# Will this change to a Trainium2 kernel pass its check?

The kernel runs 3 model parts in a row (lintf, moonenc, read2) on the 8 cores of one Trainium2 chip. It is written with Tile and Bass and kept as a source tree under src/, which a build step joins into one file. The check builds it, runs it in the instruction-level simulator with the race detector on, and compares the outputs with a reference. The source before the change passes.

## The change

~~~diff
--- a/src/moonenc/config.py
+++ b/src/moonenc/config.py
@@ -6,8 +6,9 @@
 ON_ACT = (1, 4)
 GAIN, VEC = 32, 32
 ROW = 64
-PE_A, AC_A, DV_A, PO_A = 5, 5, 12, 3
+PE_A, AC_A, DV_A, PO_A = 5, 4, 12, 3
 PE_B, AC_B, DV_B = 4, 1, 5
-PE_C, AC_C, DV_C, PO_C = 9, 8, 7, 5
-SECOND = (7, 0)
+PE_C, AC_C, DV_C, PO_C = 11, 7, 7, 5
+HALF = 208
+PROJ, SECOND = (1, 3), ((7, 4), (0, 1))
 
--- a/src/moonenc/mlp.py
+++ b/src/moonenc/mlp.py
@@ -17,14 +17,17 @@
     pool.tensor_tensor(lo[:], M.x[:], hi[:], OP.subtract).then_inc(T.poC, 1)
 def opened(K, n):
     K.pe.wait_ge(K.mm.poC, 3 + 2 * n)
-    return [(K.c.ident[: C.OWN, : C.OWN], x[:]) for x in K.m.xs[2 * n : 2 * n + 2]]
+    return [(K.c.ident[: C.OWN, : C.OWN], x) for x in K.m.xs[2 * n : 2 * n + 2]]
+def halves(K, pair):
+    return [(slice(n * C.HALF, (n + 1) * C.HALF), banks.bank(K.pairs, k)[: C.OWN, : C.HALF]) for n, k in enumerate(pair)]
 def merge(K, l, meanwhile):
     pe, act, dve, M, T = K.pe, K.act, K.dve, K.m, K.mm
     pe0, ac0, dv0 = l * C.PE_C, l * C.AC_C, l * C.DV_C
-    acc = banks.bank(K.pairs, 1)[: C.OWN, : C.D]
-    if l == 0:
-        pe.wait_ge(K.lm.y, 1)
-    mm.chain(pe, acc, [(K.c.ident[: C.OWN, : C.OWN], M.x0)] if l == 0 else opened(K, 1), stop=False)
+    sums = halves(K, C.PROJ)
+    pe.wait_ge(K.lm.y, 3 if l else 1)
+    opening = opened(K, 1) if l else [(K.c.ident[: C.OWN, : C.OWN], M.x0)]
+    for at, acc in sums:
+        mm.chain(pe, acc, [(one, x[:, at]) for one, x in opening], stop=False)
     pe.wait_ge(T.land_mix[l], 16)
     x = M.mixA[:].rearrange("p s e -> p (s e)").rearrange("p (c b) -> p b c", b=4)
     for n in range(2):
@@ -40,16 +43,18 @@
     wait_load(K, f"wo{l}")
     pe.wait_ge(T.dvC, dv0 + 1)
     pe.wait_ge(T.acC, ac0 + 1)
-    mm.chain(pe, acc, [(M.mT[:, b, :], M.w["o"][:, b, :]) for b in range(C.KB)], start=False).then_inc(T.peC, 1)
-    dve.wait_ge(T.peC, pe0 + 3)
-    norm.moments(dve, M.st, acc, C.D).then_inc(T.dvC, 1)
-    act.wait_ge(T.dvC, dv0 + 2)
-    act.activation(M.x[:], acc, AF.Copy).then_inc(T.acC, 1)
+    for n, (at, acc) in enumerate(sums):
+        mm.chain(pe, acc, [(M.mT[:, b, :], M.w["o"][:, b, at]) for b in range(C.KB)], start=False).then_inc(T.peC, 1)
+        dve.wait_ge(T.peC, pe0 + 3 + n)
+        norm.moments(dve, M.st[:, n : n + 1], acc, C.HALF).then_inc(T.dvC, 1)
+        act.wait_ge(T.dvC, dv0 + 2 + n)
+        moved = act.activation(M.x[:, at], acc, AF.Copy)
+    moved.then_inc(T.acC, 1)
     meanwhile()
-    normed.rows(K, M.x[:], T.dvC, T.poC, l * C.PO_C, dv0 + 1, (T.acC, ac0 + 2))
+    normed.rows(K, M.x[:], T.dvC, T.poC, l * C.PO_C, dv0 + 2, (T.acC, ac0 + 2))
     if l == 0:
         in_two(K, 0, (T.acC, ac0 + 2))
-    normed.turned(K, M.hM, C.GAIN + 2 * l + 1, 1, T.peC, T.acC, T.dvC, pe0 + 3, ac0 + 2, dv0 + 1)
+    normed.turned(K, M.hM, C.GAIN + 2 * l + 1, 1, T.peC, T.acC, pe0 + 4, (T.dvC, dv0 + 6))
 def hidden(K, l):
     pe, act, M, T = K.pe, K.act, K.m, K.mm
     for name in (f"up{l}0", f"up{l}1", f"b_up{l}"):
@@ -59,40 +64,48 @@
     for g, count in enumerate(C.UP):
         acc = banks.bank(K.pairs, 4 + g)
         for n in range(count):
-            for b in normed.ORDER:
-                if m + n == 0:
-                    normed.wait_block(K, b, T.acC, T.dvC, l * C.AC_C + 2, l * C.DV_C + 1)
+            for b in range(C.KB):
+                if m + n == 0 and b in (0, 3):
+                    pe.wait_ge(*((T.acC, l * C.AC_C + 3) if b else (T.dvC, l * C.DV_C + 7)))
                 k = C.KP + (b == C.KB - 1)
                 w = M.up[:k, b, :].rearrange("p (c m) -> p m c", m=C.HB)[:, m + n, :]
                 out = acc[:, n * C.OWN : (n + 1) * C.OWN]
                 last = pe.matmul(out, w, M.hM[:k, b, :], start=b == 0, stop=b == 3, skip_group_check=True)
         last.then_inc(T.peC, 1)
-        act.wait_ge(T.peC, l * C.PE_C + 6 + g)
+        act.wait_ge(T.peC, l * C.PE_C + 7 + g)
         dst = M.hid[:, m : m + count, :].rearrange("p m t -> p (m t)")
         act.activation(dst, acc[:, : count * C.OWN], AF.Gelu_apprx_tanh).then_inc(T.acC, 1)
         m += count
     act.preload_act_table(AF.Exp)
 def second(K, l):
     pe, dve, M, T = K.pe, K.dve, K.m, K.mm
-    acc = banks.bank(K.pairs, C.SECOND[l])[: C.OWN, : C.D]
+    sums = halves(K, C.SECOND[l])
     row = slice(C.ROW, C.ROW + 1)
     wait_load(K, "b_dn")
-    mm.chain(pe, acc, [(K.c.ones[row, : C.OWN], K.c.rows[row, l * C.D : (l + 1) * C.D])], stop=False)
-    if l == 0:
-        mm.chain(pe, acc, opened(K, 0), start=False, stop=False)
+    pe.wait_ge(T.acC, l * C.AC_C + 4)
+    for at, acc in sums:
+        pairs = [(K.c.ones[row, : C.OWN], K.c.rows[row, l * C.D + at.start : l * C.D + at.stop])]
+        mm.chain(pe, acc, pairs + [(one, x[:, at]) for one, x in (opened(K, 0) if l == 0 else [])], stop=False)
     for n in range(2):
         wait_load(K, f"dn{l}{n}")
     m = 0
     for g, count in enumerate(C.UP):
-        pe.wait_ge(T.acC, l * C.AC_C + 5 + g)
-        last = mm.chain(pe, acc, [(M.hid[:, m + n, :], M.dn[:, m + n, :]) for n in range(count)], start=False, stop=g == 2)
+        pe.wait_ge(T.acC, l * C.AC_C + 4 + g)
+        for at, acc in sums:
+            last = mm.chain(pe, acc, [(M.hid[:, m + n, :], M.dn[:, m + n, at]) for n in range(count)], start=False, stop=g == 2)
+            if g == 2:
+                last.then_inc(T.peC, 1)
         m += count
-    last.then_inc(T.peC, 1)
-    dve.wait_ge(T.peC, l * C.PE_C + 9)
     if l:
-        dve.tensor_tensor(M.y[:], acc, M.x[:], OP.add).then_inc(T.dvC, 1)
+        for n, (at, acc) in enumerate(sums):
+            dve.wait_ge(T.peC, C.PE_C + 10 + n)
+            dve.tensor_tensor(M.y[:, at], acc, M.x[:, at], OP.add).then_inc(T.dvC, 1)
+def result(K):
+    return [(acc, (K.mm.peC, 10 + n)) for n, (_, acc) in enumerate(halves(K, C.SECOND[0]))]
 def kept(K):
-    K.act.wait_ge(K.mm.dvA, C.DV_A + 3)
-    K.act.activation(K.m.x[:], banks.bank(K.pairs, C.SECOND[0])[: C.OWN, : C.D], AF.Copy).then_inc(K.mm.acC, 1)
+    K.act.wait_ge(K.mm.dvA, C.DV_A + 4)
+    for at, acc in halves(K, C.SECOND[0]):
+        moved = K.act.activation(K.m.x[:, at], acc, AF.Copy)
+    moved.then_inc(K.mm.acC, 1)
     in_two(K, 1, (K.mm.acC, C.AC_C), (K.lm.out_b, 16 * 2))
 
--- a/src/moonenc/normed.py
+++ b/src/moonenc/normed.py
@@ -13,40 +13,42 @@
     dve.wait_ge(*ready)
     dve.wait_ge(po, po0 + 1)
     norm.center(dve, M.xh[:], x, M.mv[:, 0:1], M.rstd[:]).then_inc(dv, 1)
-def centered(K, x, dv, po, dv0, moved=None):
-    dve, pool, M = K.dve, K.pool, K.m
-    mean, var = M.mv[:, 0:1], M.mv[:, 1:2]
-    norm.moments(dve, M.st, x, C.D).then_inc(dv, 1)
+def centered(K, parts, dv, po, dv0, moved=None):
+    dve, act, pool, M = K.dve, K.act, K.pool, K.m
+    mean, var, two = M.mv[:, 0:1], M.mv[:, 1:2], len(parts) > 1
+    for n, (x, ready) in enumerate(parts):
+        dve.wait_ge(*ready)
+        last = norm.moments(dve, M.st[:, n : n + 1], x, x.shape[-1])
+    last.then_inc(dv, 1)
     dve.wait_ge(dv, dv0 + 1)
-    dve.bn_aggr(M.mv[:], M.st[:]).then_inc(dv, 1)
+    dve.bn_aggr(M.mv[:], M.st[:, : len(parts)]).then_inc(dv, 1)
     dve.wait_ge(dv, dv0 + 2)
+    x, width = parts[0][0], parts[0][0].shape[-1]
     if moved:
         moved(dv, dv0 + 1)
         dve.wait_ge(K.lm.y, 1)
         x = M.x0
-    dve.tensor_scalar(M.xh[:], x, mean, None, OP.subtract).then_inc(dv, 1)
+    if two:
+        dve.tensor_scalar(M.nmean[:], mean, -1.0, None, OP.mult).then_inc(dv, 1)
+        act.wait_ge(dv, dv0 + 3)
+        act.activation(M.xh[:, width:], parts[1][0], AF.Identity, bias=M.nmean[:]).then_inc(K.mm.acA, 1)
+    dve.tensor_scalar(M.xh[:, :width], x, mean, None, OP.subtract).then_inc(dv, 1)
+    if not two:
+        dve.tensor_scalar(M.nmean[:], mean, -1.0, None, OP.mult).then_inc(dv, 1)
     dve.tensor_scalar(var, var, C.EPS, None, OP.add).then_inc(dv, 1)
-    pool.wait_ge(dv, dv0 + 4)
+    pool.wait_ge(dv, dv0 + 5)
     norm.inverse(pool, M.rstd[:], var, K.c.half[: C.OWN]).then_inc(po, 1)
-def turned(K, out, gain, pair, pe, ac, dv, pe0, ac0, dv0, rows=4):
+def turned(K, out, gain, pair, pe, ac, pe0, *ready):
     x = K.m.xh[:].rearrange("p (c b) -> p b c", b=4)
-    K.pe.wait_ge(dv, dv0 + rows)
-    for n in range(2):
-        bank = banks.half(K.pairs, 2 * pair + n)
-        pairs = [(bank[: C.KP, b * C.OWN : (b + 1) * C.OWN], x[:, 2 * n + b, :]) for b in range(2)]
-        mm.turn(K.pe, K.c.ident, pairs).then_inc(pe, 1)
-    for n, engine, mark in ((0, K.dve, dv), (1, K.act, ac)):
-        bank = banks.half(K.pairs, 2 * pair + n)
-        engine.wait_ge(pe, pe0 + n + 1)
-        for b in range(2):
-            src, dst = bank[: C.KP, b * C.OWN : (b + 1) * C.OWN], out[: C.KP, 2 * n + b, :]
-            at = gain + 4 * (2 * n + b)
-            g = K.c.cols[: C.KP, at : at + 1]
-            if n == 0:
-                K.dve.tensor_scalar(dst, src, g, None, OP.mult).then_inc(mark, 1)
-            else:
-                K.act.activation(dst, src, AF.Copy, scale=g).then_inc(mark, 1)
-ORDER = (0, 2, 1, 3)
-def wait_block(K, b, ac, dv, ac0, dv0):
-    K.pe.wait_ge(dv if b < 2 else ac, dv0 + 5 + b if b < 2 else ac0 + b - 1)
+    for semaphore, count in ready:
+        K.pe.wait_ge(semaphore, count)
+    most, last = (banks.half(K.pairs, 2 * pair + n)[: C.KP] for n in range(2))
+    mm.turn(K.pe, K.c.ident, [(most[:, b * C.OWN : (b + 1) * C.OWN], x[:, b, :]) for b in range(3)]).then_inc(pe, 1)
+    mm.turn(K.pe, K.c.ident, [(last[:, : C.OWN], x[:, 3, :])]).then_inc(pe, 1)
+    g = K.c.cols[: C.KP, gain : gain + 16].rearrange("p (b f) -> p b f", f=4)[:, :, 0:1]
+    K.dve.wait_ge(pe, pe0 + 1)
+    src = most[:, : 3 * C.OWN].rearrange("p (b t) -> p b t", b=3)
+    K.dve.tensor_tensor(out[: C.KP, :3, :], src, g[:, :3].to_broadcast([C.KP, 3, C.OWN]), OP.mult).then_inc(ready[0][0], 1)
+    K.act.wait_ge(pe, pe0 + 2)
+    K.act.activation(out[: C.KP, 3, :], last[:, : C.OWN], AF.Copy, scale=K.c.cols[: C.KP, gain + 12 : gain + 13]).then_inc(ac, 1)
 
--- a/src/moonenc/plan.py
+++ b/src/moonenc/plan.py
@@ -31,7 +31,8 @@
         self.mT = z.put("mT", [KP, KB, OWN], BF)
         self.hid = z.put("hid", [P, HB, OWN], BF)
         self.y = z.put("y", [OWN, D], BF)
-        self.st = z.put("st", [OWN, 1, 6], F32)
+        self.st = z.put("st", [OWN, 2, 6], F32)
+        self.nmean = z.put("nmean", [OWN, 1], F32)
         self.mv = z.put("mv", [OWN, 2], F32)
         self.rstd = z.put("rstd", [OWN, 1], F32)
         self.rq = z.put("rq", [OWN, 1], F32)
--- a/src/moonenc/program.py
+++ b/src/moonenc/program.py
@@ -23,22 +23,22 @@
     fill.wait_all(K, K.pe, WINDOWS["part"].stop)
     for l in range(2):
         if l == 0:
-            K.dve.wait_ge(K.lm.sm, 1)
             x, moved = lintf_mlp.result(K)
-            normed.centered(K, x, T.dvA, T.poA, 0, moved)
+            normed.centered(K, [(x, (K.lm.sm, 1))], T.dvA, T.poA, 0, moved)
         else:
-            normed.centered(K, banks.bank(K.pairs, C.SECOND[0])[: C.OWN, : C.D], T.dvA, T.poA, C.DV_A)
+            normed.centered(K, mlp.result(K), T.dvA, T.poA, C.DV_A)
         project.scaled(K, l)
         if l == 0:
             late.window(K, LC.LATE_WINDOWS[0])
             spin(4, 2)
         else:
             fill.turns(K, WINDOWS["norm1"])
-            spin(4, 1)
-        normed.turned(K, M.hT, C.GAIN + 2 * l, 0, T.peA, T.acA, T.dvA, l * C.PE_A, l * C.AC_A, l * C.DV_A, rows=3)
+            spin(2, 1)
+        ready = [(T.dvA, 3)] if l == 0 else [(T.dvA, C.DV_A + 4), (T.acA, C.AC_A + 1)]
+        normed.turned(K, M.hT, C.GAIN + 2 * l, 0, T.peA, T.acA, l * C.PE_A, *ready)
         if l:
             mlp.kept(K)
-        spin(4, 2)
+        spin(2 if l else 4, 2)
         project.sums(K, l)
         project.turn_by_position(K, l)
         if l == 0:
@@ -63,7 +63,7 @@
         else:
             late.total(K, 1)
             fill.window(K, WINDOWS["mix1"])
-            mlp.merge(K, l, lambda: (fill.turns(K, WINDOWS["second1"]), spin(5, 3), K.pe.wait_ge(K.lm.y, 3)))
+            mlp.merge(K, l, lambda: (fill.turns(K, WINDOWS["second1"]), spin(5, 3)))
             fill.out(K, WINDOWS["second1"], "act")
             fill.out(K, WINDOWS["second1"], "dve")
             fill.wait_all(K, K.pe, WINDOWS["mix1"].stop)
--- a/src/moonenc/project.py
+++ b/src/moonenc/project.py
@@ -2,7 +2,6 @@
 from src.common.names import AF, OP
 from src.common.stream import RING
 from src.moonenc import config as C
-from src.moonenc import normed
 from src.order import N
 def tables(K):
     pool, c, M = K.pool, K.c, K.mm
@@ -10,6 +9,8 @@
         pool.wait_ge(K.ring[N["m." + n] % RING], 16 * (N["m." + n] // RING + 1))
     pool.tensor_scalar(c.turn[:, 0], c.turn_raw[:], C.SCALE, None, OP.mult).then_inc(M.vec, 1)
     pool.tensor_copy(c.turn[:, 1], c.turn_raw[:]).then_inc(M.vec, 1)
+def base_ac(l):
+    return l * (C.AC_A + 1)
 def scaled(K, l):
     pool, M, po, base = K.pool, K.m, K.mm.poA, l * C.PO_A
     pool.wait_ge(po, base + 1)
@@ -22,14 +23,16 @@
         load = N[f"m.w{name}{l}"]
         pe.wait_ge(K.ring[load % RING], 16 * (load // RING + 1))
         out = banks.bank(K.pairs, 2 + n)[: C.OWN, : C.D]
-        for b in normed.ORDER:
-            if n == 0:
-                normed.wait_block(K, b, T.acA, T.dvA, l * C.AC_A, l * C.DV_A)
+        if l and name == "v":
+            pe.wait_ge(T.acC, C.AC_C)
+        for b in range(C.KB):
+            if n == 0 and b in (0, 3):
+                pe.wait_ge(*((T.acA, base_ac(l) + 1) if b else (T.dvA, l * C.DV_A + 6)))
             last = pe.matmul(out, M.hT[:, b, :], M.w[name][:, b, :], start=b == 0, stop=b == 3)
         last.then_inc(T.peA, 1)
 def turn_by_position(K, l):
     act, dve, pool, M, T = K.act, K.dve, K.pool, K.m, K.mm
-    pe0, ac0, dv0 = l * C.PE_A, l * C.AC_A, l * C.DV_A
+    pe0, ac0, dv0 = l * C.PE_A, base_ac(l), l * C.DV_A
     qk = K.pairs[1][: C.OWN, :, : C.D].rearrange("p t (h e) -> p t h e", e=C.E)
     for e in (act, dve):
         e.wait_ge(T.poA, (l + 1) * C.PO_A)
@@ -40,13 +43,13 @@
     act.wait_ge(T.peA, pe0 + 5)
     act.activation(M.qkv[:, :, 2, :], v, AF.Copy, scale=M.rstd[:]).then_inc(T.acA, 1)
     out = getattr(T, f"out_qkv{l}")
-    pool.wait_ge(T.acA, ac0 + 5)
+    pool.wait_ge(T.acA, ac0 + 4)
     exchange.scatter(pool, M.qkvA[:, :, 104:], M.qkv[:, :, 2, :], T.land_v[l], out, "R (i r) S c -> S (R r) i c", r=16)
     src = qk[:, :, :, :32].rearrange("p t h (m two) -> p two t h m", two=2)
     dst = M.qkv[:, :, 0:2, :32].rearrange("p h t (m two) -> p two t h m", two=2)
     for t in range(2):
         cos, sin = (M.turn[:, t, n, :].unsqueeze(1).to_broadcast([C.OWN, 8, 16]) for n in range(2))
-        dve.wait_ge(T.acA, ac0 + 3 + t)
+        dve.wait_ge(T.acA, ac0 + 2 + t)
         for n, (part, table) in enumerate(((0, cos), (1, sin), (1, cos), (0, sin))):
             product = dve.tensor_tensor(M.tmp[:, n, t], src[:, part, t], table, OP.mult)
             if t:
--- a/src/order.py
+++ b/src/order.py
@@ -10,7 +10,7 @@
     ("lm", "land_p3", 16), ("lm", "out_p", 64), "m.wo0", "r.tab1",
     ("mm", "land_qkv0", 16), ("mm", "out_qkv0", 32), "m.dn00", "m.dn01", "m.wq1", "m.wk1", "m.wv1",
     ("mm", "land_mix0", 16), ("mm", "out_mix0", 16), "r.tab2", "r.tab3",
-    ("mm", "peC", 3), "m.wo1", ("mm", "peC", 8), "m.up10", "m.up11", "m.b_up1",
+    ("mm", "peC", 4), "m.wo1", ("mm", "peC", 9), "m.up10", "m.up11", "m.b_up1",
     ("mm", "land_qkv1", 16), ("mm", "out_qkv1", 32), "m.dn10", "m.dn11", "r.g_m", "r.g_out", "r.tab4",
     ("mm", "land_mix1", 16), ("mm", "out_mix1", 16), "r.gate", "r.up", "r.wd", "r.tab5",
 )
--- a/src/read2/mlp.py
+++ b/src/read2/mlp.py
@@ -23,8 +23,11 @@
 def enter(K):
     dve, pool, R, T = K.dve, K.pool, K.r, K.rm
     wait_load(K, dve, "g_m")
-    dve.tensor_tensor(R.h1[:, : C.WIDE], R.y, R.gain[:, 0, : C.WIDE], OP.mult)
-    dve.tensor_tensor(R.h1[:, C.WIDE :], R.y[:, : C.EXTRA], R.gain[:, 0, C.WIDE :], OP.mult).then_inc(T.dv, 1)
+    for n, parts in enumerate((((0, 208, 0), (C.WIDE, C.D, 0)), ((208, C.WIDE, 208),))):
+        dve.wait_ge(K.mm.dvC, 15 + n)
+        for a, b, first in parts:
+            last = dve.tensor_tensor(R.h1[:, a:b], R.y[:, first : first + b - a], R.gain[:, 0, a:b], OP.mult)
+    last.then_inc(T.dv, 1)
     pool.wait_ge(T.dv, 1)
     exchange.gather(pool, R.h1A[:], R.h1[:], T.land_h1, T.sent, "R r c -> S (R r) c")
     inverse_rms(K, R.y, R.y[:, : C.EXTRA], 1)
--- a/src/read2/program.py
+++ b/src/read2/program.py
@@ -4,7 +4,6 @@
 def enter(K):
     def spin(count, bank=3):
         warm.spin(K.pe, K.c.ident, banks.bank(K.pairs, bank), count)
-    K.dve.wait_ge(K.mm.dvC, 15)
     mlp.enter(K)
     fill.window(K, WINDOWS["h1"])
     spin(3)
~~~

## Review

The diff rewrites merge, second and kept in src/moonenc/mlp.py around new half-width accumulators and renumbers waits on peC, acC and dvC, in hidden too. What stands around these hunks, and which engine issues each statement?

~~~text
$ cat -n src/moonenc/mlp.py | sed -n '1,80p'
1	from src.common import banks, mm, norm, warm
2	from src.common.names import AF, OP, P
3	from src.common.stream import RING
4	from src.moonenc import config as C
5	from src.moonenc import normed
6	from src.order import N
7	def wait_load(K, name):
8	    n = N["m." + name]
9	    K.pe.wait_ge(K.ring[n % RING], 16 * (n // RING + 1))
10	def in_two(K, n, *ready):
11	    pool, M, T = K.pool, K.m, K.mm
12	    hi, lo = M.xs[2 * n : 2 * n + 2]
13	    for semaphore, count in ready:
14	        pool.wait_ge(semaphore, count)
15	    pool.tensor_copy(hi[:], M.x[:]).then_inc(T.poC, 1)
16	    pool.wait_ge(T.poC, 2 + 2 * n)
17	    pool.tensor_tensor(lo[:], M.x[:], hi[:], OP.subtract).then_inc(T.poC, 1)
18	def opened(K, n):
19	    K.pe.wait_ge(K.mm.poC, 3 + 2 * n)
20	    return [(K.c.ident[: C.OWN, : C.OWN], x[:]) for x in K.m.xs[2 * n : 2 * n + 2]]
21	def merge(K, l, meanwhile):
22	    pe, act, dve, M, T = K.pe, K.act, K.dve, K.m, K.mm
23	    pe0, ac0, dv0 = l * C.PE_C, l * C.AC_C, l * C.DV_C
24	    acc = banks.bank(K.pairs, 1)[: C.OWN, : C.D]
25	    if l == 0:
26	        pe.wait_ge(K.lm.y, 1)
27	    mm.chain(pe, acc, [(K.c.ident[: C.OWN, : C.OWN], M.x0)] if l == 0 else opened(K, 1), stop=False)
28	    pe.wait_ge(T.land_mix[l], 16)
29	    x = M.mixA[:].rearrange("p s e -> p (s e)").rearrange("p (c b) -> p b c", b=4)
30	    for n in range(2):
31	        out = banks.half(K.pairs, 6 * n)
32	        mm.turn(pe, K.c.ident, [(out[: C.KP, b * C.OWN : (b + 1) * C.OWN], x[:, 2 * n + b, :]) for b in range(2)]).then_inc(T.peC, 1)
33	    for n, engine in enumerate((dve, act)):
34	        src, dst = banks.half(K.pairs, 6 * n)[: C.KP, : 2 * C.OWN], M.mT[:, 2 * n : 2 * n + 2, :].rearrange("p b t -> p (b t)")
35	        engine.wait_ge(T.peC, pe0 + n + 1)
36	        if n == 0:
37	            dve.tensor_copy(dst, src).then_inc(T.dvC, 1)
38	        else:
39	            act.activation(dst, src, AF.Copy).then_inc(T.acC, 1)
40	    wait_load(K, f"wo{l}")
41	    pe.wait_ge(T.dvC, dv0 + 1)
42	    pe.wait_ge(T.acC, ac0 + 1)
43	    mm.chain(pe, acc, [(M.mT[:, b, :], M.w["o"][:, b, :]) for b in range(C.KB)], start=False).then_inc(T.peC, 1)
44	    dve.wait_ge(T.peC, pe0 + 3)
45	    norm.moments(dve, M.st, acc, C.D).then_inc(T.dvC, 1)
46	    act.wait_ge(T.dvC, dv0 + 2)
47	    act.activation(M.x[:], acc, AF.Copy).then_inc(T.acC, 1)
48	    meanwhile()
49	    normed.rows(K, M.x[:], T.dvC, T.poC, l * C.PO_C, dv0 + 1, (T.acC, ac0 + 2))
50	    if l == 0:
51	        in_two(K, 0, (T.acC, ac0 + 2))
52	    normed.turned(K, M.hM, C.GAIN + 2 * l + 1, 1, T.peC, T.acC, T.dvC, pe0 + 3, ac0 + 2, dv0 + 1)
53	def hidden(K, l):
54	    pe, act, M, T = K.pe, K.act, K.m, K.mm
55	    for name in (f"up{l}0", f"up{l}1", f"b_up{l}"):
56	        wait_load(K, name)
57	    warm.spin(pe, K.c.ident, banks.bank(K.pairs, 6), 2)
58	    m = 0
59	    for g, count in enumerate(C.UP):
60	        acc = banks.bank(K.pairs, 4 + g)
61	        for n in range(count):
62	            for b in normed.ORDER:
63	                if m + n == 0:
64	                    normed.wait_block(K, b, T.acC, T.dvC, l * C.AC_C + 2, l * C.DV_C + 1)
65	                k = C.KP + (b == C.KB - 1)
66	                w = M.up[:k, b, :].rearrange("p (c m) -> p m c", m=C.HB)[:, m + n, :]
67	                out = acc[:, n * C.OWN : (n + 1) * C.OWN]
68	                last = pe.matmul(out, w, M.hM[:k, b, :], start=b == 0, stop=b == 3, skip_group_check=True)
69	        last.then_inc(T.peC, 1)
70	        act.wait_ge(T.peC, l * C.PE_C + 6 + g)
71	        dst = M.hid[:, m : m + count, :].rearrange("p m t -> p (m t)")
72	        act.activation(dst, acc[:, : count * C.OWN], AF.Gelu_apprx_tanh).then_inc(T.acC, 1)
73	        m += count
74	    act.preload_act_table(AF.Exp)
75	def second(K, l):
76	    pe, dve, M, T = K.pe, K.dve, K.m, K.mm
77	    acc = banks.bank(K.pairs, C.SECOND[l])[: C.OWN, : C.D]
78	    row = slice(C.ROW, C.ROW + 1)
79	    wait_load(K, "b_dn")
80	    mm.chain(pe, acc, [(K.c.ones[row, : C.OWN], K.c.rows[row, l * C.D : (l + 1) * C.D])], stop=False)
~~~

The statements of merge and hidden and the first six lines of second are visible; merge transposes into banks.half 0 and 6, and line 15 shows in_two reading M.x on pool. The new sums use banks 1 and 3 (PROJ) and 7, 4, 0, 1 (SECOND). How do banks.bank and banks.half map to PSUM addresses?

~~~text
$ grep -rnE '.*' src/common/banks.py
1:from src.common.names import BF, F32, P
2:def place(nc):
3:    return [nc.alloc_psum_tensor(f"pair{k}", [P, 2, 512], F32) for k in range(4)]
4:def bank(pairs, k):
5:    return pairs[k // 2][:, k % 2, :]
6:def half(pairs, k):
7:    return pairs[k // 2][:, k % 2, :].bitcast(BF)
~~~

The merge lines printed before show dve and act reading acc, act writing M.x, and meanwhile() called after them; the diff's program.py hunk keeps spin(5, 3) inside it. Which spins, fills and other users name banks across src, and which lines use banks.bank, banks.half, spin or K.pairs?

~~~text
$ grep -rnE 'banks\.(bank|half)|K\.pairs\[|spin\(|def (turn|chain|moments|center|inverse)\(' src
src/common/mm.py:1:def chain(pe, out, pairs, start=True, stop=True):
src/common/mm.py:6:def turn(pe, ident, pairs):
src/common/norm.py:2:def moments(dve, st, x, width, chunk=512):
src/common/norm.py:6:def inverse(pool, out, var, half):
src/common/norm.py:8:def center(dve, out, x, mean, rstd):
src/common/warm.py:2:def spin(pe, ident, bank, count):
src/common/vectors.py:2:def turn(pe, c, psum, at, n, width, blocks):
src/moonenc/mlp.py:24:    acc = banks.bank(K.pairs, 1)[: C.OWN, : C.D]
src/moonenc/mlp.py:31:        out = banks.half(K.pairs, 6 * n)
src/moonenc/mlp.py:34:        src, dst = banks.half(K.pairs, 6 * n)[: C.KP, : 2 * C.OWN], M.mT[:, 2 * n : 2 * n + 2, :].rearrange("p b t -> p (b t)")
src/moonenc/mlp.py:57:    warm.spin(pe, K.c.ident, banks.bank(K.pairs, 6), 2)
src/moonenc/mlp.py:60:        acc = banks.bank(K.pairs, 4 + g)
src/moonenc/mlp.py:77:    acc = banks.bank(K.pairs, C.SECOND[l])[: C.OWN, : C.D]
src/moonenc/mlp.py:96:    K.act.activation(K.m.x[:], banks.bank(K.pairs, C.SECOND[0])[: C.OWN, : C.D], AF.Copy).then_inc(K.mm.acC, 1)
src/moonenc/project.py:24:        out = banks.bank(K.pairs, 2 + n)[: C.OWN, : C.D]
src/moonenc/project.py:33:    qk = K.pairs[1][: C.OWN, :, : C.D].rearrange("p t (h e) -> p t h e", e=C.E)
src/moonenc/project.py:39:    v = banks.bank(K.pairs, 4)[: C.OWN, : C.D].rearrange("p (h e) -> p h e", e=C.E)
src/moonenc/normed.py:35:        bank = banks.half(K.pairs, 2 * pair + n)
src/moonenc/normed.py:39:        bank = banks.half(K.pairs, 2 * pair + n)
src/moonenc/attend.py:8:    k0, k1, q0, q1 = (banks.half(K.pairs, n)[:52] for n in (4, 5, 7, 6))
src/moonenc/attend.py:28:        out = K.pairs[i % 2][:, n, :384]
src/moonenc/attend.py:33:    softmax.minus_max(K.dve, K.m.nm[:, i : i + 1], K.pairs[i % 2][:, :, :384]).then_inc(K.mm.mx, 1)
src/moonenc/attend.py:40:    softmax.exps(act, pr, K.pairs[i % 2][:, :, :384], M.nm[:, i : i + 1], M.rs[:, i : i + 1]).then_inc(T.ex, 1)
src/moonenc/attend.py:48:    out = banks.half(K.pairs, 4 + i % 2)
src/moonenc/attend.py:52:    T, src, dst = K.mm, banks.half(K.pairs, 4 + i % 2)[:, :768], K.m.pT[:, i % 2].rearrange("p t q -> p (t q)")
src/moonenc/attend.py:68:    out = banks.bank(K.pairs, 6)[:, i * 52 : (i + 1) * 52]
src/moonenc/attend.py:76:    out = banks.bank(K.pairs, 6)[:, :312].rearrange("p (i e) -> p i e", e=52)
src/moonenc/attend.py:81:    def spin(count):
src/moonenc/attend.py:82:        warm.spin(K.pe, K.c.ident, banks.bank(K.pairs, 7), count)
src/moonenc/attend.py:87:    spin(3)
src/moonenc/attend.py:100:        spin(1)
src/moonenc/program.py:16:    def spin(bank, count):
src/moonenc/program.py:17:        warm.spin(K.pe, K.c.ident, banks.bank(K.pairs, bank), count)
src/moonenc/program.py:30:            normed.centered(K, banks.bank(K.pairs, C.SECOND[0])[: C.OWN, : C.D], T.dvA, T.poA, C.DV_A)
src/moonenc/program.py:34:            spin(4, 2)
src/moonenc/program.py:37:            spin(4, 1)
src/moonenc/program.py:41:        spin(4, 2)
src/moonenc/program.py:60:            mlp.merge(K, l, lambda: (late.window(K, LC.LATE_WINDOWS[3]), spin(0, 5), fill.wait_all(K, K.pe, WINDOWS["mix0"].stop)))
src/moonenc/program.py:66:            mlp.merge(K, l, lambda: (fill.turns(K, WINDOWS["second1"]), spin(5, 3), K.pe.wait_ge(K.lm.y, 3)))
src/read2/readout.py:7:    a, b = (banks.half(K.pairs, n) for n in (2, 3))
(99 lines in all)
~~~

The banks.py listing maps bank k and half k to one PSUM bank, pairs[k//2][:, k%2], and the second result shows that spin(bank, count) at program.py line 16 takes the bank first, so spin(5, 3) means bank 5. The usage list was cut at 40 lines. From the program.py hunk: which fills, late windows and spins stand around centered, merge and second, and in what order?

~~~text
$ cat -n src/moonenc/program.py | sed -n '1,80p'
1	from src.common import banks, warm
2	from src.lintf import config as LC
3	from src.lintf import late
4	from src.lintf import mlp as lintf_mlp
5	from src.moonenc import attend, mlp, normed, project
6	from src.moonenc import config as C
7	from src.read2 import fill
8	from src.read2.config import WINDOWS
9	def prepare(K):
10	    K.pool.memset(K.m.hM[96:, 3, :], 1.0).then_inc(K.mm.vec, 1)
11	    for n, t in enumerate((K.m.qT, K.m.kT)):
12	        K.pool.wait_ge(K.mm.vec, 3 + n)
13	        K.pool.memset(t[:], 0.0).then_inc(K.mm.vec, 1)
14	def run(K):
15	    M, T = K.m, K.mm
16	    def spin(bank, count):
17	        warm.spin(K.pe, K.c.ident, banks.bank(K.pairs, bank), count)
18	    for n, sends in (("ready", 1), ("mix", 1), ("h", 4), ("p", 4)):
19	        K.pool.wait_ge(getattr(K.lm, "out_" + n), 16 * sends)
20	    K.pool.sem_inc(T.vec, 1)
21	    for e in (K.pe, K.act, K.dve):
22	        e.wait_ge(T.vec, 6)
23	    fill.wait_all(K, K.pe, WINDOWS["part"].stop)
24	    for l in range(2):
25	        if l == 0:
26	            K.dve.wait_ge(K.lm.sm, 1)
27	            x, moved = lintf_mlp.result(K)
28	            normed.centered(K, x, T.dvA, T.poA, 0, moved)
29	        else:
30	            normed.centered(K, banks.bank(K.pairs, C.SECOND[0])[: C.OWN, : C.D], T.dvA, T.poA, C.DV_A)
31	        project.scaled(K, l)
32	        if l == 0:
33	            late.window(K, LC.LATE_WINDOWS[0])
34	            spin(4, 2)
35	        else:
36	            fill.turns(K, WINDOWS["norm1"])
37	            spin(4, 1)
38	        normed.turned(K, M.hT, C.GAIN + 2 * l, 0, T.peA, T.acA, T.dvA, l * C.PE_A, l * C.AC_A, l * C.DV_A, rows=3)
39	        if l:
40	            mlp.kept(K)
41	        spin(4, 2)
42	        project.sums(K, l)
43	        project.turn_by_position(K, l)
44	        if l == 0:
45	            late.window(K, LC.LATE_WINDOWS[1])
46	            fill.window(K, WINDOWS["qkv0"])
47	            late.send(K, 0)
48	            late.wait_all(K, K.pe, LC.LATE_WINDOWS[1].stop)
49	            fill.wait_all(K, K.pe, WINDOWS["qkv0"].stop)
50	        else:
51	            fill.free(K)
52	            fill.out(K, WINDOWS["norm1"], "dve")
53	            K.pe.wait_ge(T.acC, C.AC_C)
54	            fill.window(K, WINDOWS["qkv1"])
55	            fill.wait_all(K, K.pe, WINDOWS["qkv1"].stop)
56	        attend.run(K, l)
57	        if l == 0:
58	            late.window(K, LC.LATE_WINDOWS[2])
59	            fill.window(K, WINDOWS["mix0"])
60	            mlp.merge(K, l, lambda: (late.window(K, LC.LATE_WINDOWS[3]), spin(0, 5), fill.wait_all(K, K.pe, WINDOWS["mix0"].stop)))
61	            late.send(K, 1)
62	            late.wait_all(K, K.pe, 12)
63	        else:
64	            late.total(K, 1)
65	            fill.window(K, WINDOWS["mix1"])
66	            mlp.merge(K, l, lambda: (fill.turns(K, WINDOWS["second1"]), spin(5, 3), K.pe.wait_ge(K.lm.y, 3)))
67	            fill.out(K, WINDOWS["second1"], "act")
68	            fill.out(K, WINDOWS["second1"], "dve")
69	            fill.wait_all(K, K.pe, WINDOWS["mix1"].stop)
70	        mlp.hidden(K, l)
71	        fill.wait_all(K, K.pe, WINDOWS["second1" if l else "mix0"].stop)
72	        mlp.second(K, l)
~~~

The result showed the order: fill.turns(norm1) and a spin, which the diff moves to bank 2, precede turned at layer 1, PE waits for mix0 at line 60 inside merge and again at line 71 before second, and the lm.y wait for 3 formerly stood after fill.turns(second1). Hazards named: banks 3, 4, 0 and 7 shared with fills, lm.y moved earlier, M.st and cols layout, M.x overwrite, peC marks. Which banks does read2.fill write, and who must free them?

~~~text
$ cat -n src/read2/fill.py | sed -n '1,80p'
1	from src.common import banks, gaps, mm
2	from src.common.names import AF, P
3	from src.common.stream import RING
4	from src.read2 import config as C
5	from src.order import N
6	def wait_all(K, engine, units):
7	    engine.wait_ge(K.rm.fd, gaps.count(C.FILL, units, "dve"))
8	    engine.wait_ge(K.rm.fa, gaps.count(C.FILL, units, "act"))
9	def free(K):
10	    K.pool.wait_ge(K.lm.out_b, 16 * 2)
11	    K.pool.sem_inc(K.mm.vec, 1)
12	    for e in (K.act, K.dve):
13	        e.wait_ge(K.mm.vec, 7)
14	def turns(K, units):
15	    pe, R = K.pe, K.r
16	    for u in units:
17	        g, b = C.UNITS[u]
18	        for w in gaps.before(C.FILL, u):
19	            by = C.FILL[w][1]
20	            pe.wait_ge(K.rm.fd if by == "dve" else K.rm.fa, gaps.count(C.FILL, w + 1, by))
21	        load = N[f"r.tab{g}"]
22	        pe.wait_ge(K.ring[load % RING], 16 * (load // RING + 1))
23	        out = banks.half(K.pairs, C.FILL[u][0])
24	        if b < 4:
25	            pairs = [(out[:, t * P : (t + 1) * P], R.tab[:, g * C.TILES + t, b * P : (b + 1) * P]) for t in range(C.TILES)]
26	        else:
27	            pairs = [(out[64 * (t // 4) : 64 * (t // 4) + 64, (t % 4) * P : (t % 4 + 1) * P], R.tab[:, g * C.TILES + t, 512:]) for t in range(C.TILES)]
28	        mm.turn(pe, K.c.ident, pairs).then_inc(K.rm.fp, 1)
29	def out(K, units, engine):
30	    R = K.r
31	    for u in units:
32	        if C.FILL[u][1] != engine:
33	            continue
34	        g, b = C.UNITS[u]
35	        src = banks.half(K.pairs, C.FILL[u][0])
36	        dst, src = (R.tabT[:, C.SLOT[g], b, :], src) if b < 4 else (R.tab4[:, g, :], src[:, :512])
37	        if engine == "dve":
38	            K.dve.wait_ge(K.rm.fp, u + 1)
39	            K.dve.tensor_copy(dst, src).then_inc(K.rm.fd, 1)
40	        else:
41	            K.act.wait_ge(K.rm.fp, u + 1)
42	            K.act.activation(dst, src, AF.Copy).then_inc(K.rm.fa, 1)
43	def window(K, units):
44	    turns(K, units)
45	    out(K, units, "act")
46	    out(K, units, "dve")
~~~

fill.turns writes into the bank numbered C.FILL[u][0] on PE, waiting for the earlier fill units listed by gaps.before and for the load of its table, and out copies the result on dve or act. So the bank table decides. From C.FILL and WINDOWS in fill.py and program.py: which banks do norm1, qkv1, mix0, mix1 and second1 use, and with which engine?

~~~text
$ cat -n src/read2/config.py | sed -n '1,50p'
1	D, WIDE, EXTRA, HID, OWN, EPS = 576, 416, 160, 192, 16, 1e-6
2	KB, KP = 6, 96
3	GROUPS, TILES = 6, 8
4	HALF = 288
5	SLOT = (1, 2, 3, 0, 4, 5)
6	_WINDOWS = {
7	    "part": ((5, "act"), (6, "dve"), (3, "act"), (6, "dve")),
8	    "qkv0": ((1, "act"),),
9	    "mix0": ((2, "dve"),),
10	    "norm1": ((5, "dve"), (6, "dve")),
11	    "qkv1": ((7, "act"), (0, "dve"), (1, "act"), (7, "dve"), (0, "act")),
12	    "mix1": ((4, "dve"),),
13	    "second1": ((7, "act"), (0, "dve")),
14	    "h1": ((5, "act"), (7, "act"), (6, "act"), (4, "dve"), (5, "dve"), (7, "dve")),
15	    "pt": ((6, "act"), (7, "dve"), (3, "act"), (7, "dve")),
16	    "h2": ((6, "act"), (4, "dve"), (5, "act"), (7, "dve")),
17	}
18	_BLOCKS = [(g, b) for g in range(6) for b in range(4)]
19	UNITS = _BLOCKS[:12] + [(0, 4), (1, 4), (2, 4)] + _BLOCKS[12:16] + [(3, 4)] + _BLOCKS[16:20] + [(4, 4)] + _BLOCKS[20:] + [(5, 4)]
20	FILL = sum(_WINDOWS.values(), ())
21	WINDOWS = {}
22	for _name, _units in _WINDOWS.items():
23	    _at = max((w.stop for w in WINDOWS.values()), default=0)
24	    WINDOWS[_name] = range(_at, _at + len(_units))
~~~

norm1 uses banks 5 and 6, qkv1 banks 7, 0 and 1, mix0 bank 2, mix1 bank 4, second1 banks 7 and 0; line 71 of program.py still has PE wait for second1 before second reuses bank 0, so that pair keeps its wait. Open: banks of late.window near merge's new bank 3, and K.lm.y. Where does src name LATE or lm.y?

~~~text
$ grep -rnE 'LATE|lm\.y|T\.y\b|"y"|def centered|"x0"|"xs"|\bcols\b|"ones"|AC_C|DV_C|mm\.(acC|dvC|peC|acA)|mv\[' src
src/common/consts.py:11:        self.ones = z.put("ones", [P, P], BF)
src/common/consts.py:14:        self.cols = z.put("cols", [P, 64], F32)
src/common/vectors.py:9:def out(act, cols, psum, n, blocks):
src/common/vectors.py:12:    return act.activation(cols.rearrange("p (j v) -> p j v", v=n), src, AF.Copy)
src/moonenc/config.py:11:PE_C, AC_C, DV_C, PO_C = 9, 8, 7, 5
src/moonenc/mlp.py:23:    pe0, ac0, dv0 = l * C.PE_C, l * C.AC_C, l * C.DV_C
src/moonenc/mlp.py:26:        pe.wait_ge(K.lm.y, 1)
src/moonenc/mlp.py:64:                    normed.wait_block(K, b, T.acC, T.dvC, l * C.AC_C + 2, l * C.DV_C + 1)
src/moonenc/mlp.py:87:        pe.wait_ge(T.acC, l * C.AC_C + 5 + g)
src/moonenc/mlp.py:96:    K.act.activation(K.m.x[:], banks.bank(K.pairs, C.SECOND[0])[: C.OWN, : C.D], AF.Copy).then_inc(K.mm.acC, 1)
src/moonenc/mlp.py:97:    in_two(K, 1, (K.mm.acC, C.AC_C), (K.lm.out_b, 16 * 2))
src/moonenc/plan.py:33:        self.y = z.put("y", [OWN, D], BF)
src/moonenc/normed.py:6:    var = M.mv[:, 1:2]
src/moonenc/normed.py:8:    dve.bn_aggr(M.mv[:], M.st[:]).then_inc(dv, 1)
src/moonenc/normed.py:15:    norm.center(dve, M.xh[:], x, M.mv[:, 0:1], M.rstd[:]).then_inc(dv, 1)
src/moonenc/normed.py:16:def centered(K, x, dv, po, dv0, moved=None):
src/moonenc/normed.py:18:    mean, var = M.mv[:, 0:1], M.mv[:, 1:2]
src/moonenc/normed.py:21:    dve.bn_aggr(M.mv[:], M.st[:]).then_inc(dv, 1)
src/moonenc/normed.py:25:        dve.wait_ge(K.lm.y, 1)
src/moonenc/normed.py:44:            g = K.c.cols[: C.KP, at : at + 1]
src/moonenc/loads.py:20:            cols, rows = slice(n * C.HID // 2, (n + 1) * C.HID // 2), slice(7 * n, 7 + 6 * n)
src/moonenc/loads.py:21:            out[f"m.up{l}{n}"] = M.up[: C.KP, :, cols], up[:, :, cols]
src/moonenc/attend.py:9:    for out, tiles, cols in ((k0, range(3), slice(52, 104)), (k1, range(3, 6), slice(52, 104)), (q0, range(1), slice(0, 52)), (q1, range(1, 6), slice(0, 52))):
src/moonenc/attend.py:10:        pairs = [(out[:, n * P : (n + 1) * P], x[:, i, cols]) for n, i in enumerate(tiles)]
src/moonenc/program.py:33:            late.window(K, LC.LATE_WINDOWS[0])
src/moonenc/program.py:45:            late.window(K, LC.LATE_WINDOWS[1])
src/moonenc/program.py:48:            late.wait_all(K, K.pe, LC.LATE_WINDOWS[1].stop)
src/moonenc/program.py:53:            K.pe.wait_ge(T.acC, C.AC_C)
src/moonenc/program.py:58:            late.window(K, LC.LATE_WINDOWS[2])
src/moonenc/program.py:60:            mlp.merge(K, l, lambda: (late.window(K, LC.LATE_WINDOWS[3]), spin(0, 5), fill.wait_all(K, K.pe, WINDOWS["mix0"].stop)))
src/moonenc/program.py:66:            mlp.merge(K, l, lambda: (fill.turns(K, WINDOWS["second1"]), spin(5, 3), K.pe.wait_ge(K.lm.y, 3)))
src/read2/mlp.py:11:    mean, var = R.mv[:, 0:1], R.mv[:, 1:2]
src/read2/mlp.py:16:    dve.bn_aggr(R.mv[:], R.st[:]).then_inc(T.dv, 1)
src/read2/program.py:7:    K.dve.wait_ge(K.mm.dvC, 15)
src/lintf/norm1.py:17:    vectors.out(act, c.cols[:, :32], psum, 4, 8).then_inc(K.vec, 1)
src/lintf/norm1.py:26:        mv, mean, var, rstd = L.mv[:, i], L.mv[:, i, 0:1], L.mv[:, i, 1:2], L.rstd[:, i : i + 1]
src/lintf/norm1.py:66:    c, L, M = K.c.cols, K.l, K.lm
src/lintf/mix.py:54:        rows, cols = slice(64 * h, 64 * h + 64), slice(65 * h, 65 * h + 65)
src/lintf/mix.py:55:        act.activation(L.state[rows, slots[0] : slots[-1] + 1, cols], src[rows, :, cols], AF.Copy).then_inc(M.ac2, 1)
src/lintf/config.py:6:NEXT, LATE_N = 416, 304
(66 lines in all)
~~~

consts.py line 14 gives cols 64 columns, so gain 35 plus 16 ends at 51 and fits, and vectors.py line 12 orders the columns it is handed as groups of n, the caller's argument. That list was cut before the LATE tables, and it showed no increment of lm.y. In src/lintf, which lines of late.py set the banks, the engine order and the increments of y?

~~~text
$ grep -rnE . src/lintf/late.py
1:from src.common import banks, exchange, gaps, mm
2:from src.common.names import AF, OP, P
3:from src.lintf import config as C
4:def columns(n):
5:    return slice(C.NEXT + C.LATE_N * n, C.NEXT + C.LATE_N * (n + 1))
6:def window(K, units):
7:    pe, act, dve, L, M = K.pe, K.act, K.dve, K.l, K.lm
8:    for u in units:
9:        i, at = u // 2, columns(u % 2)
10:        for w in gaps.before(C.LATE, u):
11:            by = C.LATE[w][1]
12:            pe.wait_ge(M.bd if by == "dve" else M.ba, gaps.count(C.LATE, w + 1, by))
13:        acc = banks.bank(K.pairs, C.LATE[u][0])[:, : C.LATE_N]
14:        mm.chain(pe, acc, [(L.hid[:, m, i * P : (i + 1) * P], L.wd[:, m, at]) for m in range(4)]).then_inc(M.bp, 1)
15:        if C.LATE[u][1] == "dve":
16:            dve.wait_ge(M.bp, u + 1)
17:            dve.tensor_copy(L.part[:, i, at], acc).then_inc(M.bd, 1)
18:        else:
19:            act.wait_ge(M.bp, u + 1)
20:            act.activation(L.part[:, i, at], acc, AF.Copy).then_inc(M.ba, 1)
21:def send(K, half):
22:    pool, L, M = K.pool, K.l, K.lm
23:    pool.wait_ge(K.mm.land_qkv0, 16)
24:    pool.wait_ge(M.bd, gaps.count(C.LATE, 6 * half + 6, "dve"))
25:    pool.wait_ge(M.ba, gaps.count(C.LATE, 6 * half + 6, "act"))
26:    tiles, at = slice(3 * half, 3 * half + 3), slice(C.NEXT, C.D)
27:    mark = M.land_b1 if half else M.land_b0
28:    exchange.scatter(pool, L.got[:, tiles, at], L.part[:, tiles, at], mark, M.out_b, "R (S r) i c -> S (R r) i c", r=16)
29:def total(K, pair):
30:    pe, dve, L, M, c = K.pe, K.dve, K.l, K.lm, K.c
31:    pe.wait_ge(M.land_b0, 16)
32:    pe.wait_ge(M.land_b1, 16)
33:    row = slice(C.ROW_D, C.ROW_D + 1)
34:    for n in range(2):
35:        at = columns(n)
36:        pairs = [(c.ones[row, :96], c.rows[row, at])] + [(c.pick[:, 80 - 16 * i : 176 - 16 * i], L.got[:, i, at]) for i in range(6)]
37:        acc = banks.bank(K.pairs, 2 * pair + n)[:96, : C.LATE_N]
38:        mm.chain(pe, acc, pairs).then_inc(M.bs, 1)
39:        dve.wait_ge(M.bs, n + 1)
40:        dve.tensor_tensor(L.y[:, at], acc, L.x2[:, at], OP.add).then_inc(M.y, 1)
(43 lines in all)
~~~

late.total(K, 1) writes banks 2 and 3 and dve increments lm.y after reading each; the two increments come before merge in program order, so merge's wait for lm.y 3 guards bank 3 and waits on nothing later. Open: late windows' banks before merge at layer 0, and the shape that lintf's result hands to centered. What do LATE and result say in src/lintf?

~~~text
$ grep -rnE 'LATE|_LATE|^    \(|def result|return|moved|M\.sm|M\.y|bank\(|AF\.Identity|mm\.(dvC|acC|peC|acA|dvA)' src/lintf
src/lintf/norm1.py:9:    return (M.ac1, by_act + j) if j < act else (M.dv1, by_dve + j)
src/lintf/norm1.py:61:        return banks.half(K.pairs, 7 - j // 5)[:, (j % 5) * P : (j % 5 + 1) * P]
src/lintf/norm1.py:64:    return banks.half(K.pairs, j // 2)[:, at : at + len(tiles) * P]
src/lintf/norm1.py:73:            engine.activation(dst, src, AF.Identity, scale=gain, bias=bias).then_inc(M.ac1, 1)
src/lintf/mix.py:29:            out = banks.bank(K.pairs, SCORES[g][h])[:, i * P : (i + 1) * P]
src/lintf/mix.py:36:    src = banks.bank(K.pairs, SCORES[g][h])[:, : 3 * P].rearrange("p (i t) -> p i t", t=P)
src/lintf/mix.py:46:    acc = banks.bank(K.pairs, 1)
src/lintf/mix.py:62:        out = banks.bank(K.pairs, OUT[g])[:, (i % 3) * 130 : (i % 3 + 1) * 130]
src/lintf/mix.py:74:    out = banks.bank(K.pairs, OUT[g])[:, :390].rearrange("p (i h e) -> p i h e", i=3, h=2)
src/lintf/config.py:6:NEXT, LATE_N = 416, 304
src/lintf/config.py:7:LATE = ((5, "act"), (7, "act"), (6, "act"), (5, "act"), (7, "dve"), (6, "act"), (5, "dve"), (7, "dve"), (4, "act"), (5, "dve"), (7, "act"), (6, "act"))
src/lintf/config.py:8:LATE_WINDOWS = (range(0, 3), range(3, 7), range(7, 10), range(10, 12))
src/lintf/mlp.py:18:        acc = banks.bank(K.pairs, 4 + g % 3)
src/lintf/mlp.py:39:    acc = banks.bank(K.pairs, DOWN[i % 3])[:, : C.NEXT]
src/lintf/mlp.py:62:    mm.chain(pe, banks.bank(K.pairs, 2)[:96, : C.NEXT], pairs, stop=False)
src/lintf/mlp.py:69:    m = mm.chain(pe, banks.bank(K.pairs, 2)[:96, : C.NEXT], pairs, start=False, stop=last)
src/lintf/mlp.py:71:        m.then_inc(M.sm, 1)
src/lintf/mlp.py:72:def result(K):
src/lintf/mlp.py:74:    acc = banks.bank(K.pairs, 2)[:96, : C.NEXT]
src/lintf/mlp.py:75:    def moved(semaphore, count):
src/lintf/mlp.py:77:        act.activation(L.y[:, : C.NEXT], acc, AF.Copy).then_inc(M.y, 1)
src/lintf/mlp.py:78:    return acc, moved
src/lintf/project.py:19:    acc = {s: banks.bank(K.pairs, BANKS[g][s])[:, : C.HALF] for s in names}
src/lintf/project.py:55:        e, src = L.e[:, "qk".index(s), :], banks.bank(K.pairs, BANKS[g][s])[:, : C.HALF]
src/lintf/project.py:72:    src = banks.bank(K.pairs, BANKS[g][s])[:, : C.HALF]
src/lintf/project.py:79:    src = banks.bank(K.pairs, BANKS[g]["v"])[:, : C.HALF].rearrange("p (i h e) -> p i h e", i=3, h=2)
src/lintf/merge.py:14:        mm.chain(pe, banks.bank(K.pairs, n)[:96, :], [(K.c.ident1[:], L.xo[:, 512 * n : 512 * n + 512])], stop=False)
src/lintf/merge.py:34:        mm.chain(pe, banks.bank(K.pairs, n)[:96, :], [(L.mixA[:, r, :], L.wo[:, r, at]) for r in range(8)], start=False).then_inc(M.pe3, 1)
src/lintf/merge.py:37:    half = [banks.bank(K.pairs, n)[:96, :] for n in range(2)]
src/lintf/merge.py:70:            act.activation(L.h2[:, :, j, :], src, AF.Identity, scale=gain, bias=bias).then_inc(M.ac3, 1)
src/lintf/merge.py:73:        act.activation(L.x2[:, 512 * n : 512 * n + 512], banks.bank(K.pairs, n)[:96, :], AF.Copy).then_inc(M.ac3, 1)
src/lintf/plan.py:7:            return Zone(nc, name, "l")
src/lintf/late.py:5:    return slice(C.NEXT + C.LATE_N * n, C.NEXT + C.LATE_N * (n + 1))
src/lintf/late.py:10:        for w in gaps.before(C.LATE, u):
src/lintf/late.py:11:            by = C.LATE[w][1]
src/lintf/late.py:12:            pe.wait_ge(M.bd if by == "dve" else M.ba, gaps.count(C.LATE, w + 1, by))
src/lintf/late.py:13:        acc = banks.bank(K.pairs, C.LATE[u][0])[:, : C.LATE_N]
src/lintf/late.py:15:        if C.LATE[u][1] == "dve":
src/lintf/late.py:24:    pool.wait_ge(M.bd, gaps.count(C.LATE, 6 * half + 6, "dve"))
src/lintf/late.py:25:    pool.wait_ge(M.ba, gaps.count(C.LATE, 6 * half + 6, "act"))
(48 lines in all)
~~~

The LATE table gives banks 7, 4, 5 and 7, 6 around merge at layer 0, so no late unit writes bank 1 or 3 there; result returns a 416-wide slice of bank 2, so centered's width is right. Open: st grows and nmean is new. From the plan.py hunk: where does the zone place them, and what overlaps the tiles after them?

~~~text
$ cat -n src/moonenc/plan.py | sed -n '1,60p'
1	from src.common.arena import Zone
2	from src.common.names import BF, F32, P
3	from src.moonenc.config import D, HB, HID, KB, KP, OWN
4	class Plan:
5	    def __init__(self, nc, y):
6	        z = Zone(nc, "turnw", "m")
7	        self.w = {n: z.put("w" + n, [KP, KB, D], BF) for n in "qkvo"}
8	        self.up = z.put("up", [KP + 1, KB, HID], BF)
9	        self.dn = z.put("dn", [P, HB, D], BF)
10	        z = Zone(nc, "wo", "m")
11	        self.qkvA = z.put("qkvA", [P, 6, 156], BF, at=12288)
12	        self.mixA = z.put("mixA", [OWN, 8, 52], BF)
13	        late = z.put("hi1", [OWN, D], BF, at=8448), z.put("lo1", [OWN, D], BF)
14	        z = Zone(nc, "keep", "m", span=21696)
15	        self.x0 = y[:, :D]
16	        self.x = z.put("x", [OWN, D], F32)
17	        self.xh = z.put("xh", [OWN, D], BF)
18	        self.hT = z.put("hT", [KP, KB, OWN], BF)
19	        self.hM = z.put("hM", [KP + 1, KB, OWN], BF)
20	        self.qkv = z.put("qkv", [OWN, 8, 3, 52], BF)
21	        self.qT = z.put("qT", [P, 768], BF)
22	        self.kT = z.put("kT", [P, 768], BF)
23	        self.tmp = z.put("tmp", [OWN, 4, 2, 8, 16], F32)
24	        z.at -= 4096
25	        at = z.at
26	        self.xs = [z.put("hi0", [OWN, D], BF), z.put("lo0", [OWN, D], BF), *late]
27	        z.at = at
28	        self.pr = z.put("pr", [P, 2, 768], BF)
29	        self.pT = z.put("pT", [P, 2, 6, P], BF)
30	        self.mix = z.put("mix", [P, 6, 52], BF)
31	        self.mT = z.put("mT", [KP, KB, OWN], BF)
32	        self.hid = z.put("hid", [P, HB, OWN], BF)
33	        self.y = z.put("y", [OWN, D], BF)
34	        self.st = z.put("st", [OWN, 1, 6], F32)
35	        self.mv = z.put("mv", [OWN, 2], F32)
36	        self.rstd = z.put("rstd", [OWN, 1], F32)
37	        self.rq = z.put("rq", [OWN, 1], F32)
38	        self.turn = z.put("turn", [OWN, 2, 2, 16], F32)
39	        self.nm = z.put("nm", [P, 6], F32)
40	        self.rs = z.put("rs", [P, 6], F32)
41	NAMES = ("peA", "acA", "dvA", "poA", "peB", "acB", "dvB", "sc", "mx", "ex", "tn", "evd", "eva", "va", "peC", "acC", "dvC", "poC", "vec")
42	class Marks:
43	    def __init__(self, tc):
44	        for n in NAMES:
45	            setattr(self, n, tc.alloc_semaphore("m_" + n))
46	        self.land_qkv = [tc.alloc_semaphore(f"m_land_qkv{l}", fresh=True) for l in range(2)]
47	        self.land_qkv0, self.land_qkv1 = self.land_qkv
48	        self.land_v = [tc.alloc_semaphore(f"m_land_v{l}", fresh=True) for l in range(2)]
49	        self.land_mix = [tc.alloc_semaphore(f"m_land_mix{l}", fresh=True) for l in range(2)]
50	        self.land_mix0, self.land_mix1 = self.land_mix
51	        self.out_qkv0, self.out_qkv1, self.out_mix0, self.out_mix1 = (tc.alloc_semaphore(f"m_out{n}") for n in range(4))
~~~

With HB still unread, the plan puts st and the new nmean late in zone keep, span 21696, and hi0, lo0 over tmp and pr. Two hazards remain: another zone user behind the shifted tiles, and readers of acA that use AC_A, which is now 4 while layer 1 adds five. Where are Zone, span and fixed offsets used, and who waits on acA or uses AC_A?

~~~text
$ grep -rnE 'Zone|span|self\.at|acA|AC_A|PE_A|DV_A|at=[0-9]|^P, |HB|HID' src
src/common/arena.py:11:class Zone:
src/common/arena.py:12:    def __init__(self, nc, zone, layer, span=None):
src/common/arena.py:14:        self.size = span or self.size
src/common/arena.py:15:        self.at = 0
src/common/arena.py:17:        at = self.at if at is None else at
src/common/arena.py:23:        self.at = at + (n + 31) // 32 * 32
src/common/consts.py:2:from src.common.arena import Zone
src/common/consts.py:6:        z = Zone(nc, "const", "c")
src/moonenc/config.py:2:KB, KP, HB = 4, 104, 13
src/moonenc/config.py:3:HID = 1664
src/moonenc/config.py:9:PE_A, AC_A, DV_A, PO_A = 5, 5, 12, 3
src/moonenc/mlp.py:66:                w = M.up[:k, b, :].rearrange("p (c m) -> p m c", m=C.HB)[:, m + n, :]
src/moonenc/mlp.py:95:    K.act.wait_ge(K.mm.dvA, C.DV_A + 3)
src/moonenc/project.py:27:                normed.wait_block(K, b, T.acA, T.dvA, l * C.AC_A, l * C.DV_A)
src/moonenc/project.py:32:    pe0, ac0, dv0 = l * C.PE_A, l * C.AC_A, l * C.DV_A
src/moonenc/project.py:38:        act.activation(M.qkv[:, :, n, 32:], qk[:, n, :, 32:], AF.Copy, scale=factor[:]).then_inc(T.acA, 1)
src/moonenc/project.py:41:    act.activation(M.qkv[:, :, 2, :], v, AF.Copy, scale=M.rstd[:]).then_inc(T.acA, 1)
src/moonenc/project.py:43:    pool.wait_ge(T.acA, ac0 + 5)
src/moonenc/project.py:49:        dve.wait_ge(T.acA, ac0 + 3 + t)
src/moonenc/plan.py:1:from src.common.arena import Zone
src/moonenc/plan.py:3:from src.moonenc.config import D, HB, HID, KB, KP, OWN
src/moonenc/plan.py:6:        z = Zone(nc, "turnw", "m")
src/moonenc/plan.py:8:        self.up = z.put("up", [KP + 1, KB, HID], BF)
src/moonenc/plan.py:9:        self.dn = z.put("dn", [P, HB, D], BF)
src/moonenc/plan.py:10:        z = Zone(nc, "wo", "m")
src/moonenc/plan.py:11:        self.qkvA = z.put("qkvA", [P, 6, 156], BF, at=12288)
src/moonenc/plan.py:13:        late = z.put("hi1", [OWN, D], BF, at=8448), z.put("lo1", [OWN, D], BF)
src/moonenc/plan.py:14:        z = Zone(nc, "keep", "m", span=21696)
src/moonenc/plan.py:32:        self.hid = z.put("hid", [P, HB, OWN], BF)
src/moonenc/plan.py:41:NAMES = ("peA", "acA", "dvA", "poA", "peB", "acB", "dvB", "sc", "mx", "ex", "tn", "evd", "eva", "va", "peC", "acC", "dvC", "poC", "vec")
src/moonenc/loads.py:18:        up, dn = ins["w_up"][l].rearrange(by_dim, b=4), ins["w_down"][l].rearrange(by_dim, b=C.HB)
src/moonenc/loads.py:20:            cols, rows = slice(n * C.HID // 2, (n + 1) * C.HID // 2), slice(7 * n, 7 + 6 * n)
src/moonenc/program.py:30:            normed.centered(K, banks.bank(K.pairs, C.SECOND[0])[: C.OWN, : C.D], T.dvA, T.poA, C.DV_A)
src/moonenc/program.py:38:        normed.turned(K, M.hT, C.GAIN + 2 * l, 0, T.peA, T.acA, T.dvA, l * C.PE_A, l * C.AC_A, l * C.DV_A, rows=3)
src/read2/config.py:1:D, WIDE, EXTRA, HID, OWN, EPS = 576, 416, 160, 192, 16, 1e-6
src/read2/mlp.py:52:    mm.chain(pe, acc[:, : 2 * C.HID], [(R.hT[:, b, :], R.gu[:, b, :]) for b in range(C.KB)]).then_inc(T.pe, 1)
src/read2/mlp.py:56:    act.activation(R.th[:], acc[:, : C.HID], AF.Tanh, scale=R.rsA[:, 0:1]).then_inc(T.ac, 1)
src/read2/mlp.py:58:    dve.scalar_tensor_tensor(R.th[:], R.th[:], 1.0, acc[:, : C.HID], OP.add, OP.mult).then_inc(T.dv, 1)
src/read2/mlp.py:60:    dve.scalar_tensor_tensor(R.hid[:], R.th[:], R.rsA[:, 1:2], acc[:, C.HID : 2 * C.HID], OP.mult, OP.mult).then_inc(T.dv, 1)
src/read2/plan.py:1:from src.common.arena import ZONES, Zone
(56 lines in all)
~~~

arena.py rounds each tile up to 32 bytes; st and nmean add 64 bytes. No line outside src/moonenc that names acA was seen before the list was cut. Open: the weight loads that order.py now gates on peC 4 and 9, rows' inner counts, and other users of keep. Which lines place these loads, apply the gates, and count moments and turns?

~~~text
$ grep -rnE 'ORDER|RING =|dma_start|isinstance|"mm", "|m\.w|\.w\[|Zone\(nc, "keep|bn_stats|transpose|start=start|wait_ge\(dv, dv0|wait_ge\(po, |\(var, var|pool\.wait_ge\(dv' src
src/schedule.py:49:            found += v if isinstance(v, list) else list(v.values()) if isinstance(v, dict) else [v]
src/schedule.py:70:        nc.sync.dma_start(outs[n].rearrange("(i s r) c -> s i r c", s=8, r=16), y[n][:, :, :].rearrange("s (i r) c -> s i r c", r=16))
src/schedule.py:80:    nc.sync.dma_start(outs[2][:, :], K.r.finA[:])
src/common/mm.py:4:        last = pe.matmul(out, lhsT, rhs, start=start and n == 0, stop=stop and n == len(pairs) - 1, skip_group_check=True)
src/common/mm.py:9:        last = pe.transpose(out, src, ident[:rows, :rows])
src/common/norm.py:4:        last = dve.bn_stats(st[:, n, :], x[:, at : min(at + chunk, width)])
src/common/stream.py:1:RING = 16
src/common/stream.py:6:        if not isinstance(name, str):
src/common/stream.py:13:        queue.dma_start(*loads[name]).then_inc(K.ring[n % RING], 16)
src/common/vectors.py:7:        last = pe.transpose(out, src[:, j, :], c.ident[at : at + n, at : at + n])
src/order.py:9:    ("lm", "land_h3", 16), ("lm", "out_h", 64), "r.tab0", "m.wq0", "m.wk0", "m.wv0",
src/order.py:10:    ("lm", "land_p3", 16), ("lm", "out_p", 64), "m.wo0", "r.tab1",
src/order.py:11:    ("mm", "land_qkv0", 16), ("mm", "out_qkv0", 32), "m.dn00", "m.dn01", "m.wq1", "m.wk1", "m.wv1",
src/order.py:12:    ("mm", "land_mix0", 16), ("mm", "out_mix0", 16), "r.tab2", "r.tab3",
src/order.py:13:    ("mm", "peC", 3), "m.wo1", ("mm", "peC", 8), "m.up10", "m.up11", "m.b_up1",
src/order.py:14:    ("mm", "land_qkv1", 16), ("mm", "out_qkv1", 32), "m.dn10", "m.dn11", "r.g_m", "r.g_out", "r.tab4",
src/order.py:15:    ("mm", "land_mix1", 16), ("mm", "out_mix1", 16), "r.gate", "r.up", "r.wd", "r.tab5",
src/order.py:17:N = {name: n for n, name in enumerate(EARLY + FIRST + OWN + tuple(x for x in REST if isinstance(x, str)))}
src/moonenc/mlp.py:43:    mm.chain(pe, acc, [(M.mT[:, b, :], M.w["o"][:, b, :]) for b in range(C.KB)], start=False).then_inc(T.peC, 1)
src/moonenc/mlp.py:62:            for b in normed.ORDER:
src/moonenc/project.py:15:    pool.wait_ge(po, base + 1)
src/moonenc/project.py:22:        load = N[f"m.w{name}{l}"]
src/moonenc/project.py:25:        for b in normed.ORDER:
src/moonenc/project.py:28:            last = pe.matmul(out, M.hT[:, b, :], M.w[name][:, b, :], start=b == 0, stop=b == 3)
src/moonenc/plan.py:14:        z = Zone(nc, "keep", "m", span=21696)
src/moonenc/normed.py:7:    dve.wait_ge(dv, dv0 + 1)
src/moonenc/normed.py:9:    dve.wait_ge(dv, dv0 + 2)
src/moonenc/normed.py:10:    dve.tensor_scalar(var, var, C.EPS, None, OP.add).then_inc(dv, 1)
src/moonenc/normed.py:11:    pool.wait_ge(dv, dv0 + 3)
src/moonenc/normed.py:14:    dve.wait_ge(po, po0 + 1)
src/moonenc/normed.py:20:    dve.wait_ge(dv, dv0 + 1)
src/moonenc/normed.py:22:    dve.wait_ge(dv, dv0 + 2)
src/moonenc/normed.py:28:    dve.tensor_scalar(var, var, C.EPS, None, OP.add).then_inc(dv, 1)
src/moonenc/normed.py:29:    pool.wait_ge(dv, dv0 + 4)
src/moonenc/normed.py:33:    K.pe.wait_ge(dv, dv0 + rows)
src/moonenc/normed.py:49:ORDER = (0, 2, 1, 3)
src/moonenc/loads.py:17:            out[f"m.w{n}{l}"] = M.w[n][:], ins["w_" + n][l].rearrange(by_dim, b=4)
src/build.py:28:        if isinstance(n, (ast.FunctionDef, ast.AsyncFunctionDef, ast.ClassDef)):
src/build.py:30:        elif isinstance(n, (ast.Import, ast.ImportFrom)):
src/build.py:32:        elif isinstance(n, COMPS):
(67 lines in all)
~~~

order.py line 13 held peC 3 and 8, loads.py line 17 loads into M.w, and normed.py lines 8, 10 and 15 give rows three dvC increments; the diff's 4 and 9 follow the new marks. The visible part names keep only in plan.py, but that list was cut, so another user stays open, likely harmless. Does the changed kernel pass?

## Verdict

1. The change splits merge, second and y into two 208-wide sums in separate banks, and turned into three blocks plus one. 2. Loads: wo1 overwrote M.w after peC 3; the second projection chain now gives 4. Turns give 5 and 6, hidden 7 to 9, second 10 and 11, so order.py's 4 and 9 follow the last reads of wo0 and up0. 3. Bank 3: late.total(K, 1) writes it and dve reads it (late.py 37-40); the earlier lm.y 3 wait guards the new sum, and those increments precede merge, so no cycle. The later turn into bank 3 waits for dvC, which follows acC ac0+2 in rows. 4. Bank 4: second waits for the first Gelu (acC 4); late.wait_all(12) precedes hidden. At layer 1 the spins move to bank 2, and v waits for kept's acC 7. Bank 0 keeps the second1 wait at program.py 71. 5. Counts: acA gives 4, then 5 with act's half of xh, and base_ac(1) is 5; dvA remains 12; dvC reaches 15 and 16, matching read2. 6. Memory: cols has 64 columns, the slice ends at 51; keep grows by 64 bytes. Another layer's use of keep and attend's last waits before bank 3 were not read; both remain open and are weighed as likely safe. The stale-load and bank 3 risks weigh most; both are guarded.

Forecast: passes.

## The check

~~~text
tile_stack_lintf_moonenc_read2.py: 41 modules, 1885 lines
Relative error of output 0 in the simulator: 3.094e-03
Relative error of output 1 in the simulator: 3.564e-03
Relative error of output 2 in the simulator: 9.168e-03
1 passed
~~~

## What the pass rests on

The changed kernel passed. The lm.y wait in merge, now 3 at layer 1 ahead of the new sum in bank 3, is the order that replaces the later wait in the old meanwhile. Does the race detector's source in lib/concourse name PSUM?

~~~text
$ grep -rnE 'RaceCondition|race_detect|SemaphoreRace' lib/concourse
(library or docs, not printed)
~~~

An error for PSUM banks, a subclass of RaceCondition, stands at lib/concourse/race_detector.pyi line 44, so PSUM is in the detector's view. From that line on: does the stub say which pair of accesses to one PSUM bank raises which name?

~~~text
$ cat -n lib/concourse/race_detector.pyi | sed -n '1,80p'
(library or docs, not printed)
~~~

The stub says that two engines in one PSUM bank and partition quadrant with nothing ordering them raise PsumBankConflict, reads included. At layer 1 late.total's dve reads bank 3 and increments lm.y to 3; merge then starts its second sum there on PE. Does the check report that pair once merge waits for lm.y 1 at both layers?

The wait for lm.y 3 at the head of merge guards bank 3 at layer 1. late.total(K, 1) sums its second column range there, dve adds L.x2 to that sum, writes L.y and raises lm.y to 3. The projection's second half now starts in bank 3. With a wait for 1, reached at layer 0, no line read orders PE's opening matmul after that dve read, since dve's next marks reach PE only after the opening. The kernel should fail with the race detector's bank conflict.

~~~diff
--- a/src/moonenc/mlp.py
+++ b/src/moonenc/mlp.py
@@ -24,7 +24,7 @@
     pe, act, dve, M, T = K.pe, K.act, K.dve, K.m, K.mm
     pe0, ac0, dv0 = l * C.PE_C, l * C.AC_C, l * C.DV_C
     sums = halves(K, C.PROJ)
-    pe.wait_ge(K.lm.y, 3 if l else 1)
+    pe.wait_ge(K.lm.y, 1)
     opening = opened(K, 1) if l else [(K.c.ident[: C.OWN, : C.OWN], M.x0)]
     for at, acc in sums:
         mm.chain(pe, acc, [(one, x[:, at]) for one, x in opening], stop=False)
~~~

Data race: the race detector should stop the run with PsumBankConflict, or plain RaceCondition, between a PE matmul opening merge's second sum in bank 3 (pair1) and the dve tensor_tensor at src/lintf/late.py line 40.

~~~text
tile_stack_lintf_moonenc_read2.py: 41 modules, 1885 lines
E   concourse.bass_interp.WorkerRaceCondition: Worker process crashed during simulation: 1 (exit code 1), 2 (exit code 1), 3 (exit code 1), 4 (exit code 1), 5 (exit code 1), 6 (exit code 1), 7 (exit code 1), 8 (exit code 1)
E   Worker 1 raised bass_rust.PsumBankConflict: PSUM bank conflict (core 0): PE WRITE(pair1) and the earlier DVE READ(pair1) both use PSUM bank 3, partitions 0-31, and nothing orders them: the earlier instruction is DVE instruction #152 and engine PE is only synchronized with DVE instructions through #148. Two engines may not access one 2048-byte PSUM bank within the same 32-partition quadrant at the same time, reads included and whether or not their bytes overlap (here partitions 0-95 on DVE and 0-95 on PE): the bank is one single-ported RAM per partition and the hardware does not arbitrate. On trn2 the NEFF runs to completion and NRT reports TRAINIUM_NC_ERROR_TYPE_PSUM_COLLISION (NRT_EXEC_COMPLETED_WITH_ERR, code 1004), a colliding read can return corrupted data and a colliding Activation or DVE write is mostly dropped; measured for every pairing of a PE write, an Activation read or write and a DVE read or write in one block, clean across quadrants and across banks. Order the two with a semaphore wait, or put them on different banks. (neuron-cc's scheduler fences such pairs, in a p
E   Prior Instruction I-2235 : DVE TensorTensor wait:S[l_bs]>=2 out=[dt.bfloat16@timed_kernel/l_y_134_set+720:[[1024, 96], [1, 304]]] in=[dt.float32@pair1_set+512:[[1024, 96], [1, 304]], dt.float32@timed_kernel/l_x2_133_set+720:[[1024, 96], [1, 304]]] op=AluOpType.add  update:S[l_y]++1 layer=timed_kernel
E   Current Instruction I-2251 :  PE Matmult out=[dt.float32@pair1_set+512:[[1024, 96], [1, 208]]] in=[dt.bfloat16@timed_kernel/m_hi1_148_set+208:[[416, 96], [1, 208]], dt.bfloat16@timed_kernel/c_ident_94_set:[[128, 96], [1, 96]]] start_tensor_calc=True stop_tensor_calc=False tile_size=(128, 128) tile_position=(0, 0)  layer=timed_kernel
E   Prior READ AP: PhysicalAccessPattern(ap=[[1024, 96], [1, 304]], offset=512, dtype=dt.float32, dynamic_ap_info=None, memref='pair1', memsetref='pair1_set', shape_register=None, bass_ap=None)
E   Current WRITE AP: PhysicalAccessPattern(ap=[[1024, 96], [1, 208]], offset=512, dtype=dt.float32, dynamic_ap_info=None, memref='pair1', memsetref='pair1_set', shape_register=None, bass_ap=None)
E   Prior Instruction Traceback:
E     File "test_sim_stack_lintf_moonenc_read2.py", line 1161, in test_tile_stack_lintf_moonenc_read2
E       _rtest()
E     File "test_sim_stack_lintf_moonenc_read2.py", line 867, in test_tile_stack_lintf_moonenc_read2
E       _ret = tile_stack_lintf_moonenc_read2_kernel(tc, ins, outs)
E     File "src/main.py:12, in tile_stack_lintf_moonenc_read2_kernel
E       schedule__run(tc, ins, outs)
E     File "src/schedule.py:64, in schedule__run
E       moonenc_program__run(K)
E     File "src/moonenc/program.py:64, in moonenc_program__run
E       lintf_late__total(K, 1)
E     File "src/lintf/late.py:40, in lintf_late__total
E       dve.tensor_tensor(L.y[:, at], acc, L.x2[:, at], common_names__OP.add).then_inc(M.y, 1)
E   Current Instruction Traceback:
E     File "test_sim_stack_lintf_moonenc_read2.py", line 1161, in test_tile_stack_lintf_moonenc_read2
E       _rtest()
E     File "test_sim_stack_lintf_moonenc_read2.py", line 867, in test_tile_stack_lintf_moonenc_read2
E       _ret = tile_stack_lintf_moonenc_read2_kernel(tc, ins, outs)
E     File "src/main.py:12, in tile_stack_lintf_moonenc_read2_kernel
E       schedule__run(tc, ins, outs)
E     File "src/schedule.py:64, in schedule__run
E       moonenc_program__run(K)
E     File "src/moonenc/program.py:66, in moonenc_program__run
E       moonenc_mlp__merge(K, l, lambda: (read2_fill__turns(K, read2_config__WINDOWS["second1"]), spin(5, 3)))
E     File "src/moonenc/mlp.py:30, in moonenc_mlp__merge
E       common_mm__chain(pe, acc, [(one, x[:, at]) for one, x in opening], stop=False)
E     File "src/common/mm.py:4, in common_mm__chain
E       last = pe.matmul(out, lhsT, rhs, start=start and n == 0, stop=stop and n == len(pairs) - 1, skip_group_check=True)
E   (The other workers' errors are in this exception's `raised`, and on stderr.)
1 failed
~~~

## Why

At layer 1, late.total(K, 1) has PE write its second sum into bank 3 (pair1). The second dve tensor_tensor of src/lintf/late.py line 40 reads that bank and raises lm.y to 3. The change puts the second half of merge's sum in the same bank, and in src/moonenc/mlp.py PE waits for lm.y 3 before opening it. With this wait lowered to 1, the race detector raised PsumBankConflict between PE's opening matmul and that dve read; with it at 3, the check passed. The runs isolate this wait alone: the peC gates in src/order.py, the acA counts and the sharing of bank 4 were not tested separately. Here PE's first layer-1 write to bank 3 after late.total held behind a wait for lm.y 3 and failed behind a wait for 1.

Read before the verdict: src/moonenc/mlp.py:1-80, src/moonenc/program.py:1-80, src/read2/fill.py:1-80, src/read2/config.py:1-50, src/moonenc/plan.py:1-60.
